# Will this change to a Trainium2 kernel pass its check?

The kernel runs 3 model parts in a row (pythia1b, helium, granmoe) on the 8 cores of one Trainium2 chip. It is written with Tile and Bass and kept as a source tree under src/, which a build step joins into one file. The check builds it, runs it in the instruction-level simulator with the race detector on, and compares the outputs with a reference. The source before the change passes.

## The change

~~~diff
--- a/src/schedule.py
+++ b/src/schedule.py
@@ -75,32 +75,26 @@
         down.tiles(k, s, LATE, EVEN)
     k.x.scatter_parts(p.recv[LATE][0][:], p.part[LATE][0][:])
     with Section(k) as s:
-        load_behind(k, s, down.tiles(k, s, LATE, ODD[:4]), 0)
-        down.tiles(k, s, LATE, ODD[4:])
+        down.tiles(k, s, LATE, ODD)
     k.x.scatter_parts(p.recv[LATE][1][:], p.part[LATE][1][:])
-def load_behind(k, s, mark, i):
-    wait(k.nc.sync, mark)
-    k.stream.run(s, helium_load.gate_up(k, 1)[i:i + 1])
 def late_exchange(k):
     p = k.py
     with Section(k) as s:
         up.tiles(k, s, EARLY, (0,))
         wait(k.nc.vector, k.mark["hid", EARLY, 0])
         fold.tile_on_dve(k, s, LATE, 0)
-        up.tiles(k, s, EARLY, (1,))
-        load_behind(k, s, (k.pe, k.pe.n), 1)
-        up.tiles(k, s, EARLY, (2,))
+        up.tiles(k, s, EARLY, (1, 2))
         fold.tile_on_dve(k, s, LATE, 1)
         up.tiles(k, s, EARLY, (3, 4))
-        load_behind(k, s, (k.pe, k.pe.n), 2)
     for j in range(2):
         k.x.gather_tiles(p.y[j][:], p.own[LATE][j][:])
 def helium(k):
     p = k.py
     with Section(k) as s:
         last = [(f, *up.product(k, s, EARLY, f)) for f in (5, 6, 7)]
-        load_behind(k, s, last[-1][-1], 3)
         up.finish(k, s, EARLY, *last[0])
+        wait(k.nc.sync, last[-1][-1])
+        k.stream.run(s, helium_load.gate_up(k, 1))
         gains = helium_norm.gains(k, s, 0)
         for one in last[1:]:
             up.finish(k, s, EARLY, *one)
@@ -120,6 +114,7 @@
         keys.pad(k, s)
         k.stream.run(s, granmoe_load.cache(k, "v"))
     with Section(k) as s:
+        down.tiles(k, s, EARLY, EVEN[:4])
         helium_down.tiles(k, s, range(8))
     k.x.scatter_parts(k.he.recv[0][:], k.he.part[0][:])
     with Section(k) as s:
@@ -128,21 +123,21 @@
 def granmoe(k):
     p, he = k.py, k.he
     with Section(k) as s:
-        down.tiles(k, s, EARLY, EVEN[:2])
+        down.tiles(k, s, EARLY, EVEN[4:6])
         helium_fold.tile(k, s, 0)
     k.x.send(k.gr.y1[:], he.own[0][:, LAST], repeat="R p t -> S p R t")
     k.x.scatter_parts(he.recv[1][:], he.part[1][:])
     with Section(k) as s:
         k.nc.scalar.preload_act_table(ACT.Sqrt)
-        down.tiles(k, s, EARLY, EVEN[2:6])
+        down.tiles(k, s, EARLY, EVEN[6:])
+        down.tiles(k, s, EARLY, ODD[:1])
         h, squared = granmoe_norm.rows(k, s)
         root = granmoe_norm.root(k, s, squared)
         there = granmoe_project.emit(k, s, h, root)
-        down.tiles(k, s, EARLY, EVEN[6:])
     k.x.scatter_parts(p.recv[EARLY][0][:], p.part[EARLY][0][:])
     with Section(k) as s:
+        down.tiles(k, s, EARLY, ODD[1:2])
         new, _ = granmoe_project.turn(k, s, there)
-        down.tiles(k, s, EARLY, ODD[:2])
         folded = helium_fold.tile_on_dve(k, s, 1)
         down.tiles(k, s, EARLY, ODD[2:4])
         rows.turn(k, s, he.own, (0, 1), he.rows, he.rows[:, :, :, 0], folded)
~~~

## Review

The diff removes load_behind, moves the helium gate_up(k, 1) loads to one point in helium(), and shifts down.tiles calls of EARLY tiles ahead of the helium down tiles. What do the surrounding lines of src/schedule.py run up to the first hunk, and which sections and marks enclose them?

~~~text
$ cat -n src/schedule.py | sed -n '1,80p'
1	from src.common import rows, setup, warm
2	from src.common.exchange import Exchange
3	from src.common.kernel import Kernel
4	from src.common.names import ACT, ENG
5	from src.common.order import Section, wait
6	from src.granmoe import keys, load as granmoe_load, mix as granmoe_mix, norm as granmoe_norm, output, project as granmoe_project
7	from src.granmoe import rotation, scores as granmoe_scores
8	from src.granmoe.plan import Plan as GranmoePlan
9	from src.helium import down as helium_down, fold as helium_fold, gate, load as helium_load, norm as helium_norm
10	from src.helium.config import LAST
11	from src.helium.plan import Plan as HeliumPlan
12	from src.pythia1b import down, fold, load, mix, norm, project, scores, tables, up
13	from src.pythia1b.config import EARLY, LATE
14	from src.pythia1b.plan import Plan as PythiaPlan
15	EVEN, ODD = range(0, 16, 2), range(1, 16, 2)
16	def run(tc, ins, outs):
17	    k = Kernel(tc, ins, outs)
18	    setup.place(k)
19	    k.py, k.he, k.gr = PythiaPlan(k), HeliumPlan(k), GranmoePlan(k)
20	    targets = [*k.py.recv[LATE], *k.py.recv[EARLY], *k.py.y, k.gr.y1, *k.he.recv, k.gr.recv, k.he.rows, *k.py.rows[EARLY]]
21	    with tc.manual_schedule():
22	        setup.early(k)
23	        first_loads(k)
24	        k.x = Exchange(k, [t[:] for t in targets] + [k.py.late_rows[:, :, :, :]], 17)
25	        first_rows(k)
26	        attention_and_late_rows(k)
27	        late_exchange(k)
28	        helium(k)
29	        granmoe(k)
30	        ends(k)
31	        k.x.close()
32	    k.arena.close()
33	def first_loads(k):
34	    with Section(k) as s:
35	        load.rows(k, s)
36	        k.nc.scalar.preload_act_table(ACT.Sqrt)
37	        k.stream.batch(s, k.small[5], load.angles(k) + granmoe_load.angles(k), k.nc.scalar)
38	        k.stream.batch(s, k.small[0], k.vectors[0].loads(), k.nc.sync)
39	        k.stream.batch(s, k.small[1], k.vectors[1].loads(), k.nc.sync)
40	        wait(k.nc.gpsimd, k.mark["x", 2])
41	        s.frees(k.pool.up(k.nc.gpsimd.memset(k.py.seen[:], 0.0)), k.py.seen)
42	def first_rows(k):
43	    load.own_columns(k)
44	    with Section(k) as s:
45	        for name, marks in zip(("w_k", "w_q", "w_v"), (k.stream.run(s, w) for w in load.projections(k))):
46	            for i, mark in enumerate(marks):
47	                k.mark[name, i] = mark
48	        k.stream.run(s, load.weights(k))
49	        vectors, more = norm.emit(k, s)
50	        project.emit(k, s, vectors, more)
51	def attention_and_late_rows(k):
52	    p = k.py
53	    with Section(k) as s:
54	        k.stream.run(s, helium_load.gate_up(k, 0) + granmoe_load.projections(k))
55	        rest = scores.emit(k, s)
56	        up.tiles(k, s, LATE, (0,))
57	        project.turn_values(k, s)
58	        for one in rest:
59	            scores.divide(k, s, *one)
60	        up.tiles(k, s, LATE, (1, 2))
61	        mix.turn(k, s, LATE)
62	        up.tiles(k, s, LATE, (3,))
63	        mix.values(k, s, LATE)
64	        up.tiles(k, s, LATE, (4,))
65	        mix.turn(k, s, EARLY)
66	        up.tiles(k, s, LATE, (5,))
67	        mix.values(k, s, EARLY)
68	        up.tiles(k, s, LATE, (6, 7))
69	        s.frees(k.mark["scores"], p.q, p.k)
70	    with Section(k) as s:
71	        tables.residual(k, s)
72	        rotation.spread(k, s)
73	    rotation.emit(k)
74	    with Section(k) as s:
75	        down.tiles(k, s, LATE, EVEN)
76	    k.x.scatter_parts(p.recv[LATE][0][:], p.part[LATE][0][:])
77	    with Section(k) as s:
78	        load_behind(k, s, down.tiles(k, s, LATE, ODD[:4]), 0)
79	        down.tiles(k, s, LATE, ODD[4:])
80	    k.x.scatter_parts(p.recv[LATE][1][:], p.part[LATE][1][:])
~~~

Lines 1-80 show sections and the removed load_behind at line 78; lines after 80 were not shown. Continuing from the diff's later hunks: in which order do helium() and granmoe() put the loads, scatters, and tiles before the change?

~~~text
$ cat -n src/schedule.py | sed -n '80,159p'
80	    k.x.scatter_parts(p.recv[LATE][1][:], p.part[LATE][1][:])
81	def load_behind(k, s, mark, i):
82	    wait(k.nc.sync, mark)
83	    k.stream.run(s, helium_load.gate_up(k, 1)[i:i + 1])
84	def late_exchange(k):
85	    p = k.py
86	    with Section(k) as s:
87	        up.tiles(k, s, EARLY, (0,))
88	        wait(k.nc.vector, k.mark["hid", EARLY, 0])
89	        fold.tile_on_dve(k, s, LATE, 0)
90	        up.tiles(k, s, EARLY, (1,))
91	        load_behind(k, s, (k.pe, k.pe.n), 1)
92	        up.tiles(k, s, EARLY, (2,))
93	        fold.tile_on_dve(k, s, LATE, 1)
94	        up.tiles(k, s, EARLY, (3, 4))
95	        load_behind(k, s, (k.pe, k.pe.n), 2)
96	    for j in range(2):
97	        k.x.gather_tiles(p.y[j][:], p.own[LATE][j][:])
98	def helium(k):
99	    p = k.py
100	    with Section(k) as s:
101	        last = [(f, *up.product(k, s, EARLY, f)) for f in (5, 6, 7)]
102	        load_behind(k, s, last[-1][-1], 3)
103	        up.finish(k, s, EARLY, *last[0])
104	        gains = helium_norm.gains(k, s, 0)
105	        for one in last[1:]:
106	            up.finish(k, s, EARLY, *one)
107	        k.nc.scalar.preload_act_table(ACT.Sqrt)
108	        gains += helium_norm.gains(k, s, 1)
109	        total = helium_norm.squares(k, s)
110	        first = [gate.first_products(k, s, gains), *(gate.products(k, s, f) for f in (1, 2))]
111	        rows.turn(k, s, p.own[LATE], (0, 1), p.rows[LATE], p.rows[LATE][:, :, 0])
112	        root = helium_norm.root(k, s, total)
113	        for f, made in enumerate(first):
114	            gate.finish(k, s, f, *made, root)
115	        gate.tiles(k, s, (3,), root)
116	        k.stream.run(s, helium_load.down(k) + granmoe_load.output(k) + granmoe_load.cache(k, "k"))
117	    rows.send(k, p.late_rows, p.rows[LATE])
118	    with Section(k) as s:
119	        gate.tiles(k, s, (4, 5, 6), root)
120	        keys.pad(k, s)
121	        k.stream.run(s, granmoe_load.cache(k, "v"))
122	    with Section(k) as s:
123	        helium_down.tiles(k, s, range(8))
124	    k.x.scatter_parts(k.he.recv[0][:], k.he.part[0][:])
125	    with Section(k) as s:
126	        helium_down.tiles(k, s, range(8, 16))
127	        output.zeros(k, s)
128	def granmoe(k):
129	    p, he = k.py, k.he
130	    with Section(k) as s:
131	        down.tiles(k, s, EARLY, EVEN[:2])
132	        helium_fold.tile(k, s, 0)
133	    k.x.send(k.gr.y1[:], he.own[0][:, LAST], repeat="R p t -> S p R t")
134	    k.x.scatter_parts(he.recv[1][:], he.part[1][:])
135	    with Section(k) as s:
136	        k.nc.scalar.preload_act_table(ACT.Sqrt)
137	        down.tiles(k, s, EARLY, EVEN[2:6])
138	        h, squared = granmoe_norm.rows(k, s)
139	        root = granmoe_norm.root(k, s, squared)
140	        there = granmoe_project.emit(k, s, h, root)
141	        down.tiles(k, s, EARLY, EVEN[6:])
142	    k.x.scatter_parts(p.recv[EARLY][0][:], p.part[EARLY][0][:])
143	    with Section(k) as s:
144	        new, _ = granmoe_project.turn(k, s, there)
145	        down.tiles(k, s, EARLY, ODD[:2])
146	        folded = helium_fold.tile_on_dve(k, s, 1)
147	        down.tiles(k, s, EARLY, ODD[2:4])
148	        rows.turn(k, s, he.own, (0, 1), he.rows, he.rows[:, :, :, 0], folded)
149	        helium_fold.arrived(k, s)
150	    rows.send_tiles(k, he.rows)
151	    with Section(k) as s:
152	        down.tiles(k, s, EARLY, ODD[4:])
153	        folded = fold.tile_on_dve(k, s, EARLY, 0)
154	    k.x.scatter_parts(p.recv[EARLY][1][:], p.part[EARLY][1][:])
155	    with Section(k) as s:
156	        turned = keys.pairs(k, s, range(12))
157	        wait(k.nc.sync, turned[5])
158	        rows.turn(k, s, p.own[EARLY], (0,), p.rows[EARLY][0], p.rows[EARLY][0][:, :, 0], folded)
159	        there = granmoe_scores.emit(k, s, turned)
~~~

Lines 98-154 show the order before the change; by the diff, EVEN[:4] of EARLY now runs before helium_down.tiles(range(8)), and ODD[:1] before the scatter at line 142. Which weights, part tiles, PSUM banks and marks does down.tiles, imported at line 12 from src.pythia1b, take and release?

~~~text
$ cat -n src/pythia1b/down.py | sed -n '1,70p'
1	from src.common import evacuate, matmul
2	from src.common.names import P
3	from src.pythia1b.config import FF_TILES, HALF, HEAD_TILES
4	def tile(k, s, half, d, engine):
5	    nc, p = k.nc, k.py
6	    bank = k.banks.next(s)
7	    cols = slice(d * P, (d + 1) * P)
8	    pairs = [(p.w_o[:, m, cols], p.mix[half][:, m, :]) for m in range(HEAD_TILES)]
9	    pairs += [(p.w_down[f // 2][:, f % 2, cols], p.hid[half][f][:]) for f in range(FF_TILES)]
10	    done = matmul.group(k, bank, bank.f[:, 0:HALF], pairs)
11	    there = evacuate.copy(k, engine or (nc.scalar if d // 2 % 2 else nc.vector), bank, done, p.part[half][d % 2][:, d // 2, :], bank.f[:, 0:HALF])
12	    s.frees(there, p.part[half][d % 2])
13	    k.mark["down"] = there
14	    return done
15	def tiles(k, s, half, which, engine=None):
16	    p = k.py
17	    for d in which:
18	        done = tile(k, s, half, d, engine)
19	    s.frees(done, p.w_o, *p.w_down, p.mix[half], *p.hid[half])
20	    return done
~~~

down.py lines 6-13 take a bank, copy into p.part[half][d % 2] and overwrite k.mark["down"]; line 19 frees w_o, w_down, mix and hid. Following PythiaPlan from schedule.py line 14: where do part, hid, w_down, w_o and mix lie, and who shares those bytes?

~~~text
$ cat -n src/pythia1b/plan.py | sed -n '1,60p'
1	from src.common.names import BF, F32, P
2	from src.pythia1b.config import FF_TILES, HALF, K, Q, ROWS
3	class Plan:
4	    def __init__(self, k):
5	        a = k.arena.place
6	        self.w_k = a("early", 0, "w_k", [P, K, 256], BF, (0, 2))
7	        self.w_q = a("early", 8192, "w_q", [P, K, 256], BF, (0, 2))
8	        self.w_v = a("early", 16384, "w_v", [P, K, 256], BF, (0, 2))
9	        self.x = [a("early", 24576 + 4096 * i, f"x{i}", [P, 2048], BF, (0, 1)) for i in range(3)]
10	        self.xt = a("early", 36864, "xt", [P, K, ROWS], BF, (1, 2))
11	        self.ha = a("early", 49152, "ha", [P, K, ROWS + 2], BF, (1, 2))
12	        self.hm = a("hm", 0, "hm", [P, K, ROWS + 2], BF, (1, 6))
13	        self.w_o = a("mlp", 0, "w_o", [P, 2, 2048], BF, (0, 10))
14	        self.w_up = [a("mlp", 8192 * (1 + i), f"w_up{i}", [P, 4, 1024], BF, (0, 6)) for i in range(4)]
15	        self.w_down = [a("mlp", 8192 * (5 + i), f"w_down{i}", [P, 2, 2048], BF, (0, 10)) for i in range(4)]
16	        self.stats = a("att", 14208, "stats", [P, 2, 4, 6], F32, (1, 2))
17	        self.sums = a("att", 14400, "sums", [P, 2], F32, (1, 2))
18	        self.junk = a("att", 5376, "junk", [P, 2048], BF, (1, 1))
19	        self.mv = a("att", 14496, "mv", [P, 2, 3], F32, (1, 2))
20	        self.var = a("att", 14528, "var", [P, 2, 2], F32, (1, 2))
21	        self.split = a("att", 14560, "split", [P, 2, 2, 3], BF, (1, 2))
22	        self.mean = a("part", 6144, "mean_bc", [P, ROWS], F32, (2, 8))
23	        self.root = a("part", 7680, "root_bc", [P, ROWS], F32, (2, 8))
24	        self.tmp = [a("part", 9216 + 1536 * i, f"tmp{i}", [P, ROWS], F32, (2, 2)) for i in range(2)]
25	        self.pre = [a("part", 9216 + 768 * i, f"pre{i}", [P, HALF], F32, (3, 8)) for i in range(4)]
26	        self.folded = a("const", 1632, "folded", [P, 14, 2], F32, (2, 6))
27	        self.up_bias = a("const", 1760, "up_bias", [P, FF_TILES, 2], F32, (2, 6))
28	        self.soft = a("const", 1536, "soft", [Q, 4, 4], F32, (3, 4))
29	        self.bias = a("const", 1600, "bias_od", [P, 2], F32, (0, 11))
30	        self.xc = a("att", 2304, "xc", [P, 3, 256], BF, (1, 6))
31	        self.angle_rows = a("att", 1536, "angle_rows", [Q, 2, P], BF, (0, 1))
32	        self.angles = a("part", 2048, "angles", [Q, 4, 4, 32], BF, (0, 2))
33	        self.xct = a("att", 0, "xct", [P, 2, ROWS], BF, (0, 11))
34	        self.cos = a("att", 3840, "cos", [64, ROWS], BF, (0, 2))
35	        self.sin = a("att", 4608, "sin", [64, ROWS], BF, (0, 2))
36	        self.k = a("att", 5376, "k", [P, 2, ROWS], BF, (2, 4))
37	        self.q = a("att", 6912, "q", [P, 2, ROWS], BF, (2, 4))
38	        self.v = a("att", 8448, "v", [P, 3, 256], BF, (2, 4))
39	        self.vt = a("part", 0, "vt", [P, 2, ROWS], BF, (2, 4))
40	        self.turn = a("att", 9984, "turn", [64, 2, ROWS], F32, (2, 2))
41	        self.p = [a("att", 9984 + 768 * i, f"p{i}", [Q, ROWS], BF, (3, 4)) for i in range(4)]
42	        self.pt = [a("att", 3840, "pt_early", [P, 2, HALF], BF, (4, 4)), a("att", 13056, "pt_late", [P, 3, HALF], BF, (4, 4))]
43	        self.mix = [a("att", 1536, "mix_early", [P, 2, HALF], BF, (4, 10)), a("att", 4608, "mix_late", [P, 2, HALF], BF, (4, 5))]
44	        self.hid = [[a("hid", 3072 * (1 - h) + 384 * f, f"hid{h}{f}", [P, HALF], BF, (4, 5) if h else (6, 10)) for f in range(FF_TILES)] for h in range(2)]
45	        self.part = [[a("part", 3072 * j, f"part{h}{j}", [P, 8, HALF], BF, (5, 6) if h else (10, 11)) for j in range(2)] for h in range(2)]
46	        self.recv = [None, [a("late", 3072 * j, f"recv1{j}", [P, 8, HALF], BF, (0, 6)) for j in range(2)]]
47	        self.recv[0] = [a(*at, f"recv0{j}", [P, 8, HALF], BF, life) for j, (at, life) in enumerate(((("att", 2304), (7, 11)), (("mlp", 24576), (10, 11))))]
48	        self.y = [a("late", 6144 + 3072 * j, f"y{j}", [P, 8, HALF], BF, (0, 10)) for j in range(2)]
49	        self.own = [[a("small", 6144 + 768 * (1 - h) + 384 * j, f"own{h}{j}", [P, HALF], BF, (5, 11)) for j in range(2)] for h in range(2)]
50	        self.seen = a("const", 1824, "seen", [1, 16], BF, (0, 1))
51	        self.acc = [a("early", 29824, "acc0", [P, 4, HALF], F32, (10, 10)), a("early", 56320, "acc1", [P, 4, HALF], F32, (6, 6))]
52	        self.rows = [[a("mlp", 16384 + 4096 * j, f"rows0{j}", [Q, 2, 8, P], BF, (10, 11)) for j in range(2)], a("small", 8448, "rows1", [Q, 2, 1, 256], BF, (6, 11))]
53	        self.late_rows = k.nc.dram_tensor("late_rows", [Q, 2, 8, 256], BF)
~~~

The diff calls helium_load.gate_up(k, 1) and helium_down; schedule.py line 11 imports HeliumPlan. Where do the helium weight tiles, part and hid lie, and is any placed on bytes that a pythia tile must first release?

~~~text
$ cat -n src/helium/plan.py | sed -n '1,60p'
1	from src.common.names import BF, F32, P
2	from src.helium.config import FF, K, PARTS, ROWS
3	class Plan:
4	    def __init__(self, k):
5	        a = k.arena.place
6	        self.w_gate = [a("early", at, f"w_gate{i}", [P, K, PARTS[i][1]], BF, (3, 8)) for i, at in enumerate((0, 32768))]
7	        self.w_up = [a("early", at, f"h_w_up{i}", [P, K, PARTS[i][1]], BF, (3, 8)) for i, at in enumerate((16384, 44544))]
8	        self.w_down = [a("mlp", 8192 * (1 + i), f"h_w_down{i}", [P, 2, 2048], BF, (8, 9)) for i in range(3)]
9	        self.w_down.append(a("mlp", 32768, "h_w_down3", [P, 1, 2048], BF, (8, 9)))
10	        self.g = [a("early", 56320 + 768 * i, f"g{i}", [P, ROWS], F32, (8, 8)) for i in range(2)]
11	        self.u = [a("early", 57856 + 768 * i, f"u{i}", [P, ROWS], F32, (8, 8)) for i in range(2)]
12	        self.root = a("early", 59392, "root", [P, ROWS], F32, (8, 8))
13	        self.sq = [a("att", 11520 + 1536 * i, f"sq{i}", [P, 4, ROWS], BF, (8, 8)) for i in range(2)]
14	        self.acc = [a("part", 0 + 1536 * i, f"h_acc{i}", [P, 2, ROWS], F32, (8, 8)) for i in range(2)]
15	        self.sums = a("small", 11008, "h_sums", [P, ROWS], BF, (8, 8))
16	        self.seen = a("small", 9472, "h_seen", [1, 16], BF, (10, 10))
17	        self.h = [a("att", 5376 + 3072 * j, f"h{j}", [P, 8, ROWS], BF, (8, 8)) for j in range(2)]
18	        self.hid = [a("hid", 384 * f, f"h_hid{f}", [P, ROWS], BF, (8, 9)) for f in range(len(FF))]
19	        self.part = [a("part", 6144 + 3072 * j, f"h_part{j}", [P, 8, ROWS], BF, (9, 10)) for j in range(2)]
20	        self.recv = [a("late", 3072 * j, f"h_recv{j}", [P, 8, ROWS], BF, (9, 11)) for j in range(2)]
21	        self.own = [a("small", 7680 + 384 * j, f"h_own{j}", [P, ROWS], BF, (10, 11)) for j in range(2)]
22	        self.rows = a("mlp", 8192, "h_rows", [96, 2, 2, 8, P], BF, (10, 11))
~~~

Both plans show pythia part[EARLY] 0 at offset 0 of region part with life (10, 11), and h_acc0 and h_acc1 at offsets 0 and 1536 there with life (8, 8); the helium weights gate and up 1 lie at 32768 and 44544 of early. How does Section, imported from src.common.order at schedule.py line 5, order an early write of part against a free of h_acc, and how does wait act on an engine?

~~~text
$ cat -n src/common/order.py | sed -n '1,70p'
1	class Count:
2	    def __init__(self, tc, name):
3	        self.name, self.sem = name, tc.alloc_semaphore(name)
4	        self.n = 0
5	        self.entry = 0
6	        self.seen = {}
7	    def up(self, inst, after=None, by=1):
8	        if after is not None and after[1] > after[0].entry:
9	            inst.wait_op(after[0].sem, after[1] - after[0].entry, "sem-ge")
10	        inst.then_inc(self.sem, by)
11	        self.n += by
12	        return self, self.n
13	def flat(marks):
14	    for mark in marks:
15	        if isinstance(mark, list):
16	            yield from flat(mark)
17	        elif mark is not None:
18	            yield mark
19	def wait(engine, *marks):
20	    for mark in flat(marks):
21	        count, value = mark
22	        if value > count.entry and value > count.seen.get(engine, 0):
23	            engine.wait_ge(count.sem, value - count.entry)
24	            count.seen[engine] = value
25	class Section:
26	    def __init__(self, k):
27	        self.k, self.done, self.last, self.constants = k, {}, {}, {}
28	    def __enter__(self):
29	        for count in self.k.counts:
30	            count.entry = count.n
31	            count.seen = {}
32	        self.guard = self.k.tc.tile_critical(done=self.done)
33	        self.guard.__enter__()
34	        self.banks = {}
35	        self.k.section = self
36	        return self
37	    def frees(self, mark, *tensors):
38	        count, value = mark
39	        assert value > count.entry, "a mark from before this section"
40	        for t in tensors:
41	            before = self.last.get((t.name, count.name))
42	            self.last[t.name, count.name] = (count, max(value, before[1] if before else 0), t)
43	    def __exit__(self, *exc):
44	        if exc[0] is None:
45	            for bank in self.banks.values():
46	                for mark in flat([bank.free]):
47	                    if mark[1] > mark[0].entry:
48	                        self.frees(mark, bank.tensor)
49	            for count, value, t in self.last.values():
50	                self.done.setdefault((count.sem, value - count.entry), []).append(t[:])
51	            for count in self.k.counts:
52	                if count.n > count.entry:
53	                    self.done.setdefault((count.sem, count.n - count.entry), [])
54	            if self.done:
55	                self.done[next(iter(self.done))].extend(t[:] for t in self.constants.values())
56	            self.k.section = None
57	        return self.guard.__exit__(*exc)
~~~

The same plans leave open how the loads of gate_up(k, 1) are queued. The diff replaces four k.stream.run calls by one of all pieces; what does run in src/common do per load: which queue, which semaphore, how many slots, and which earlier load does it wait for?

~~~text
$ cat -n src/common/stream.py | sed -n '1,60p'
1	from src.common.order import Count, wait
2	LANES = 8
3	class Stream:
4	    def __init__(self, k):
5	        self.nc = k.nc
6	        self.lanes = [Count(k.tc, f"lane{i}") for i in range(LANES)]
7	        self.last = [None] * LANES
8	        self.turn = 0
9	    def load(self, s, tensor, dst, src, queue=None):
10	        i = self.turn % LANES
11	        self.turn += 1
12	        queue = queue or self.nc.sync
13	        wait(queue, self.last[i])
14	        self.last[i] = self.lanes[i].up(queue.dma_start(out=dst, in_=src), by=16)
15	        s.frees(self.last[i], tensor)
16	        return self.last[i]
17	    def batch(self, s, count, loads, queue):
18	        for _, dst, src in loads:
19	            mark = count.up(queue.dma_start(out=dst, in_=src), by=16)
20	        s.frees(mark, *(tensor for tensor, _, _ in loads))
21	        return mark
22	    def run(self, s, loads):
23	        return [self.load(s, tensor, dst, src) for tensor, dst, src in loads]
~~~

order.py shows frees at section exit and wait skipping marks from before the section; stream.py lines 10-11 rotate eight lanes. Arena behaviour was not shown. The pythia plan puts EARLY part in region part from life 10, yet it is now written in the section at schedule.py 122. Which other tensors in src lie in that region, and where are Arena.place and the banks' next defined?

~~~text
$ grep -rnE '"part"|def place|def next|class |def gate_up|w_gate\[|h_w_up|he\.w_up|PARTS|FF =|he\.acc' src
src/common/arena.py:12:    "part": 12288,
src/common/arena.py:15:class Arena:
src/common/arena.py:28:    def place(self, region, at, name, shape, dtype, phases):
src/common/banks.py:2:class Bank:
src/common/banks.py:8:class Banks:
src/common/banks.py:12:    def next(self, section):
src/common/stream.py:3:class Stream:
src/common/order.py:1:class Count:
src/common/order.py:25:class Section:
src/common/setup.py:5:def place(k):
src/common/vectors.py:6:class Vectors:
src/common/vectors.py:13:        self.rows = place("part" if self.quad else "const", 0 if self.quad else at, "rows_" + set_name, shape, BF, (0, 1))
src/common/exchange.py:6:class Exchange:
src/common/kernel.py:6:class Kernel:
src/pythia1b/plan.py:3:class Plan:
src/pythia1b/plan.py:22:        self.mean = a("part", 6144, "mean_bc", [P, ROWS], F32, (2, 8))
src/pythia1b/plan.py:23:        self.root = a("part", 7680, "root_bc", [P, ROWS], F32, (2, 8))
src/pythia1b/plan.py:24:        self.tmp = [a("part", 9216 + 1536 * i, f"tmp{i}", [P, ROWS], F32, (2, 2)) for i in range(2)]
src/pythia1b/plan.py:25:        self.pre = [a("part", 9216 + 768 * i, f"pre{i}", [P, HALF], F32, (3, 8)) for i in range(4)]
src/pythia1b/plan.py:32:        self.angles = a("part", 2048, "angles", [Q, 4, 4, 32], BF, (0, 2))
src/pythia1b/plan.py:39:        self.vt = a("part", 0, "vt", [P, 2, ROWS], BF, (2, 4))
src/pythia1b/plan.py:45:        self.part = [[a("part", 3072 * j, f"part{h}{j}", [P, 8, HALF], BF, (5, 6) if h else (10, 11)) for j in range(2)] for h in range(2)]
src/granmoe/plan.py:3:class Plan:
src/build.py:43:class Module:
src/build.py:112:            self.edit(n.lineno, line.index(n.name.encode(), line.index(b"class " if isinstance(n, ast.ClassDef) else b"def ", n.col_offset) + 4), n.name, self.prefix + n.name)
src/build.py:181:    def place(name):
src/helium/config.py:2:FF = [128] * 6 + [112]
src/helium/config.py:3:PARTS = [(0, 512), (512, 368)]
src/helium/gate.py:18:    s.frees(done, p.w_gate[f // 4], p.w_up[f // 4], *p.h)
src/helium/plan.py:2:from src.helium.config import FF, K, PARTS, ROWS
src/helium/plan.py:3:class Plan:
src/helium/plan.py:6:        self.w_gate = [a("early", at, f"w_gate{i}", [P, K, PARTS[i][1]], BF, (3, 8)) for i, at in enumerate((0, 32768))]
src/helium/plan.py:7:        self.w_up = [a("early", at, f"h_w_up{i}", [P, K, PARTS[i][1]], BF, (3, 8)) for i, at in enumerate((16384, 44544))]
src/helium/plan.py:14:        self.acc = [a("part", 0 + 1536 * i, f"h_acc{i}", [P, 2, ROWS], F32, (8, 8)) for i in range(2)]
src/helium/plan.py:19:        self.part = [a("part", 6144 + 3072 * j, f"h_part{j}", [P, 8, ROWS], BF, (9, 10)) for j in range(2)]
src/helium/load.py:2:from src.helium.config import PARTS
src/helium/load.py:5:def gate_up(k, part):
src/helium/load.py:6:    first, n = PARTS[part]
src/helium/load.py:8:    for t, name in ((k.he.w_gate[part], "helium_w_gate"), (k.he.w_up[part], "helium_w_up")):
~~~

The grep lists the literals of region part, Arena.place at arena.py line 28, and gate.py line 18 indexing w_gate by f // 4, so pieces of part 1 are read only for f 4 to 6; how those literals wait for each other was not shown. How does the arena make part00 wait for h_acc0 and h_acc1?

~~~text
$ cat -n src/common/arena.py | sed -n '1,70p'
1	from concourse import mybir
2	from src.common.names import BF, F32
3	REGIONS = {
4	    "const": 2752,
5	    "late": 12288,
6	    "small": 12064,
7	    "mlp": 73728,
8	    "early": 61504,
9	    "hm": 12352,
10	    "att": 14592,
11	    "hid": 6144,
12	    "part": 12288,
13	    "tail": 5120,
14	}
15	class Arena:
16	    def __init__(self, nc):
17	        self.nc = nc
18	        self.base, at = (nc.sbuf_base + 31) // 32 * 32, 0
19	        self.guard = nc.sbuf_tensor("arena", [128, sum(REGIONS.values())], mybir.dt.uint8)
20	        self.guard.__enter__()
21	        self.start = {}
22	        for name, size in REGIONS.items():
23	            self.start[name] = at
24	            at += size
25	        self.placed = []
26	    def close(self):
27	        self.guard.__exit__(None, None, None)
28	    def place(self, region, at, name, shape, dtype, phases):
29	        size = {BF: 2, F32: 4}[dtype]
30	        for n in shape[1:]:
31	            size *= n
32	        assert at % 32 == 0 and at + size <= REGIONS[region], (name, at, size, REGIONS[region])
33	        lo = self.start[region] + at
34	        for other, a, b, life in self.placed:
35	            if lo < b and a < lo + size:
36	                assert phases[0] > life[1] or life[0] > phases[1], f"{name} {phases} meets {other} {life}"
37	        self.placed.append((name, lo, lo + size, phases))
38	        return self.nc.alloc_sbuf_tensor_at(name, shape, dtype, offset=self.base + lo)
~~~

The same grep placed Banks.next at banks.py line 12, and down.py line 6 calls it. How are the PSUM banks handed round and freed, so that EARLY down tiles ahead of helium_down tiles in one section stay ordered against the earlier owner?

~~~text
$ cat -n src/common/banks.py | sed -n '1,40p'
1	from src.common.names import BF, F32, P
2	class Bank:
3	    def __init__(self, nc, i):
4	        self.tensor = nc.alloc_psum_tensor(f"bank{i}", [P, 512], F32)
5	        self.f = self.tensor[:]
6	        self.b = self.tensor[:].bitcast(BF)
7	        self.free = None
8	class Banks:
9	    def __init__(self, nc):
10	        self.ring = [Bank(nc, i) for i in range(8)]
11	        self.turn = 0
12	    def next(self, section):
13	        bank = self.ring[self.turn % 8]
14	        self.turn += 1
15	        section.banks[bank.tensor.name] = bank
16	        return bank
~~~

arena.py lines 34-38 check lives only when placing and give fixed addresses; order between sections was not shown there. banks.py lines 10-16 keep a ring of eight with no wait. down.py line 13 rewrites k.mark["down"], and banks carry free marks. Which lines read that mark, set or wait on bank.free, or take banks.next?

~~~text
$ grep -rnE '"down"|\.free\b|banks\.next|def (group|copy|emit|turn|tile_on_dve|tile|rows|root)\(' src
src/common/evacuate.py:3:def copy(k, engine, bank, ready, out, in_):
src/common/evacuate.py:6:        bank.free = k.act.up(engine.copy(out=out, in_=in_))
src/common/evacuate.py:8:        bank.free = k.dve.up(engine.tensor_copy(out=out, in_=in_))
src/common/evacuate.py:9:    return bank.free
src/common/evacuate.py:13:        bank.free = k.act.up(engine.activation(out=out, in_=in_, func=ACT.Identity, bias=column, scale=1.0))
src/common/evacuate.py:15:        bank.free = k.dve.up(engine.tensor_scalar_add(out, in_, column))
src/common/evacuate.py:16:    return bank.free
src/common/evacuate.py:24:    bank.free = k.dve.up(inst)
src/common/evacuate.py:25:    return bank.free
src/common/evacuate.py:28:    bank.free = k.dve.up(k.nc.vector.tensor_scalar(out=out, in0=in_, scalar1=column, scalar2=factor, op0=ALU.add, op1=ALU.mult))
src/common/evacuate.py:29:    return bank.free
src/common/transpose.py:4:    wait(nc.tensor, bank.free, *marks)
src/common/warm.py:4:    bank = k.banks.next(s)
src/common/warm.py:6:    wait(k.nc.tensor, bank.free)
src/common/warm.py:9:    bank.free = k.pe.up(inst)
src/common/banks.py:7:        self.free = None
src/common/order.py:46:                for mark in flat([bank.free]):
src/common/rows.py:4:def turn(k, s, own, which, rows, out, *marks):
src/common/rows.py:6:    bank = k.banks.next(s)
src/common/rms.py:12:    bank.free = k.act.up(nc.scalar.activation(out=out, in_=sums, func=ACT.Sqrt, bias=eps, scale=1.0 / features))
src/common/rms.py:14:    wait(nc.vector, bank.free)
src/common/vectors.py:23:    def turn(self, s, landed=None):
src/common/vectors.py:25:        bank = k.banks.next(s)
src/common/matmul.py:2:def group(k, bank, out, pairs, *marks):
src/common/matmul.py:4:    wait(nc.tensor, bank.free, *marks)
src/common/softmax.py:12:    bank.free = k.act.up(nc.scalar.activation(out=out, in_=scores, func=ACT.Exp, bias=stat[:, 0:1], scale=scale, accum_out=stat[:, 1:2]))
src/common/softmax.py:13:    return bank.free
src/common/softmax.py:19:def rows(k, bank, ready, scores, out, stat, scale=1.0):
src/pythia1b/down.py:4:def tile(k, s, half, d, engine):
src/pythia1b/down.py:6:    bank = k.banks.next(s)
src/pythia1b/down.py:13:    k.mark["down"] = there
src/pythia1b/mix.py:4:def turn(k, s, half):
src/pythia1b/mix.py:6:    bank = k.banks.next(s)
src/pythia1b/mix.py:25:        bank = k.banks.next(s)
src/pythia1b/norm.py:18:def turn(k, s, i, h, reader):
src/pythia1b/norm.py:20:    bank = k.banks.next(s)
src/pythia1b/norm.py:25:    s.frees(bank.free, p.xt)
src/pythia1b/norm.py:27:def emit(k, s):
src/pythia1b/norm.py:44:def root(k, s, first, last):
src/pythia1b/norm.py:61:        bank = k.banks.next(s)
(113 lines in all)
~~~

evacuate.py lines 6-8 set bank.free after the copy and matmul.py line 4 makes the tensor engine wait for it, so ring reuse inside a section is guarded; the printed 39 of 113 lines did not show readers of k.mark["down"] in granmoe or helium. Which lines in src read that mark, and where else are banks taken?

~~~text
$ grep -rnE 'mark\["down"|banks\.next\(|mark\.get|"gate_up"' src
src/common/warm.py:4:    bank = k.banks.next(s)
src/common/rows.py:6:    bank = k.banks.next(s)
src/common/vectors.py:25:        bank = k.banks.next(s)
src/pythia1b/down.py:6:    bank = k.banks.next(s)
src/pythia1b/down.py:13:    k.mark["down"] = there
src/pythia1b/mix.py:6:    bank = k.banks.next(s)
src/pythia1b/mix.py:25:        bank = k.banks.next(s)
src/pythia1b/norm.py:20:    bank = k.banks.next(s)
src/pythia1b/norm.py:61:        bank = k.banks.next(s)
src/pythia1b/tables.py:6:    bank = k.banks.next(s)
src/pythia1b/tables.py:23:        bank = k.banks.next(s)
src/pythia1b/project.py:18:    banks = [k.banks.next(s) for _ in tiles]
src/pythia1b/project.py:29:    wait(nc.vector, done, k.mark.get(("tmp", slot % 2)))
src/pythia1b/project.py:41:    bank = k.banks.next(s)
src/pythia1b/fold.py:8:    wait(k.nc.vector, k.mark.get("acc"))
src/pythia1b/fold.py:18:    bank = k.banks.next(s)
src/pythia1b/up.py:8:    bank = k.banks.next(s)
src/pythia1b/up.py:22:    m = norm.centre(k, bank, done, HALF, columns(half), pre, kept[:, 0:1], m, k.mark.get(("pre", f % 4)))
src/pythia1b/scores.py:7:    bank = k.banks.next(s)
src/pythia1b/rotary.py:6:    bank = k.banks.next(s)
src/pythia1b/rotary.py:11:    wait(nc.gpsimd, there, angles, k.mark.get("turned"))
src/pythia1b/rotary.py:13:    wait(nc.vector, swapped, angles, k.mark.get("turned"))
src/granmoe/mix.py:8:    bank = k.banks.next(s)
src/granmoe/mix.py:18:    bank = k.banks.next(s)
src/granmoe/norm.py:14:    bank = k.banks.next(s)
src/granmoe/output.py:10:    bank = k.banks.next(s)
src/granmoe/output.py:21:    bank = k.banks.next(s)
src/granmoe/output.py:29:        bank = k.banks.next(s)
src/granmoe/project.py:7:    bank = k.banks.next(s)
src/granmoe/project.py:18:    bank = k.banks.next(s)
src/granmoe/project.py:23:    vbank = k.banks.next(s)
src/granmoe/rotation.py:6:    bank = k.banks.next(s)
src/granmoe/scores.py:6:    bank = k.banks.next(s)
src/granmoe/keys.py:7:    bank = k.banks.next(s)
src/helium/down.py:7:    bank = k.banks.next(s)
src/helium/norm.py:28:    bank = k.banks.next(s)
src/helium/gate.py:11:    bank = k.banks.next(s)
src/helium/gate.py:22:    banks = [k.banks.next(s) for _ in range(2)]
src/helium/gate.py:33:    wait(nc.vector, done, root, k.mark.get(("g", f % 2)))
src/helium/fold.py:17:    bank = k.banks.next(s)
~~~

The grep shows down.py line 13 as the only literal use of k.mark["down"] in src, so no literal reader exists; banks are taken also in granmoe/norm.py, granmoe/project.py and helium/down.py, whose bodies were not read. Overlaps, lanes, gate reads and copies close on printed lines; Tile's ordering between sections and banks held in granmoe stay open, weighed as low. Does the check pass?

## Verdict

1. The change gathers the gate_up(k, 1) loads in helium() behind last[-1][-1] and starts EARLY down tiles before helium_down.
2. Late weights: w_gate1 and h_w_up1 are now loaded wholly in the section from line 100. gate.py line 18 frees them by f // 4; tiles 0 to 3 there use part 0, and tiles 4, 5, 6 run in the next section, line 119. No read precedes the loads inside one section.
3. h_w_down lies over pythia w_up (mlp 8192 on). The sync wait on last[-1][-1] still stands before line 116.
4. Lanes: stream.py lines 13-14 make a load wait for its lane's last one if that was in the same section (order.py line 22); the order of loads is unchanged.
5. part00 (part 0 to 3072) is written before its declared life 10. h_acc0 and h_acc1 lie there with life (8, 8), and h_part starts at 6144, so the section at 122 has no overlap in that region. EARLY hid starts at hid 3072, above h_hid. Ordering after h_acc rests on the boundary between sections, likely by address; the library was not read.
6. Banks: matmul.py line 4 waits for bank.free, set by evacuate.py lines 6-8. Banks held by granmoe norm and project were not read: open, likely harmless, since fewer down tiles separate emit from turn.
7. All EVEN tiles still precede the scatter at line 142. The main risk, step 5, likely holds: passes.

Forecast: passes.

## The check

~~~text
tile_stack_pythia1b_helium_granmoe.py: 49 modules, 1501 lines
Relative error of output 0 in the simulator: 3.685e-03
Relative error of output 1 in the simulator: 4.546e-03
Relative error of output 2 in the simulator: 4.607e-03
1 passed
~~~

## What the pass rests on

The check passed, so the loads at the new place are ordered before their readers. Step 2 of the verdict leaned on the section boundary between the loads and gate tiles 4 to 6. Does helium/gate.py itself wait for the weight loads, or do the loads' marks reach it nowhere?

~~~text
$ cat -n src/helium/gate.py | sed -n '1,60p'
1	from src.common.names import ACT, ALU, P
2	from src.common.order import wait
3	from src.helium.config import FF, K, ROWS
4	ORDER = [2 * r + j for j in range(2) for r in range(8)]
5	def step(k, w, f, out, i):
6	    nc, p, n, c = k.nc, k.he, FF[f], ORDER[i]
7	    weights = w[f // 4][:, c, f % 4 * P:f % 4 * P + n]
8	    return nc.tensor.matmul(out, lhsT=weights, rhs=p.h[c % 2][:, c // 2, :], start=i == 0, stop=i == K - 1)
9	def products(k, s, f):
10	    nc, p, n = k.nc, k.he, FF[f]
11	    bank = k.banks.next(s)
12	    wait(nc.tensor, bank.free)
13	    outs = [bank.f[0:n, 0:ROWS], bank.f[0:n, ROWS:2 * ROWS]]
14	    for w, out in zip((p.w_gate, p.w_up), outs):
15	        for i in range(K):
16	            inst = step(k, w, f, out, i)
17	    done = k.pe.up(inst)
18	    s.frees(done, p.w_gate[f // 4], p.w_up[f // 4], *p.h)
19	    return (bank, bank), outs, done
20	def first_products(k, s, gains):
21	    nc, p = k.nc, k.he
22	    banks = [k.banks.next(s) for _ in range(2)]
23	    wait(nc.tensor, *(bank.free for bank in banks))
24	    outs = [bank.f[:, 0:ROWS] for bank in banks]
25	    for i in range(K):
26	        wait(nc.tensor, gains[i])
27	        for w, out in zip((p.w_gate, p.w_up), outs):
28	            inst = step(k, w, 0, out, i)
29	    return banks, outs, k.pe.up(inst)
30	def finish(k, s, f, banks, outs, done, root):
31	    nc, p, n = k.nc, k.he, FF[f]
32	    g, u = p.g[f % 2], p.u[f % 2]
33	    wait(nc.vector, done, root, k.mark.get(("g", f % 2)))
34	    banks[0].free = k.dve.up(nc.vector.tensor_tensor(out=g[0:n], in0=outs[0], in1=p.root[0:n], op=ALU.mult))
35	    wait(nc.scalar, banks[0].free)
36	    b = k.act.up(nc.scalar.activation(out=g[0:n], in_=g[0:n], func=ACT.Silu))
37	    banks[1].free = k.dve.up(nc.vector.tensor_tensor(out=u[0:n], in0=outs[1], in1=p.root[0:n], op=ALU.mult))
38	    wait(nc.vector, b, banks[1].free)
39	    there = k.dve.up(nc.vector.tensor_tensor(out=p.hid[f][0:n], in0=g[0:n], in1=u[0:n], op=ALU.mult))
40	    k.mark["g", f % 2] = there
41	    s.frees(there, p.hid[f], g, u, p.root)
42	    s.frees(b, g)
43	def tiles(k, s, which, root):
44	    for f in which:
45	        finish(k, s, f, *products(k, s, f), root)
~~~

The changed schedule now stands in src. Around the loads in helium(), and in what follows them in that section and the next one: in which section do the gate tiles run?

~~~text
$ cat -n src/schedule.py | sed -n '74,125p'
74	    with Section(k) as s:
75	        down.tiles(k, s, LATE, EVEN)
76	    k.x.scatter_parts(p.recv[LATE][0][:], p.part[LATE][0][:])
77	    with Section(k) as s:
78	        down.tiles(k, s, LATE, ODD)
79	    k.x.scatter_parts(p.recv[LATE][1][:], p.part[LATE][1][:])
80	def late_exchange(k):
81	    p = k.py
82	    with Section(k) as s:
83	        up.tiles(k, s, EARLY, (0,))
84	        wait(k.nc.vector, k.mark["hid", EARLY, 0])
85	        fold.tile_on_dve(k, s, LATE, 0)
86	        up.tiles(k, s, EARLY, (1, 2))
87	        fold.tile_on_dve(k, s, LATE, 1)
88	        up.tiles(k, s, EARLY, (3, 4))
89	    for j in range(2):
90	        k.x.gather_tiles(p.y[j][:], p.own[LATE][j][:])
91	def helium(k):
92	    p = k.py
93	    with Section(k) as s:
94	        last = [(f, *up.product(k, s, EARLY, f)) for f in (5, 6, 7)]
95	        up.finish(k, s, EARLY, *last[0])
96	        wait(k.nc.sync, last[-1][-1])
97	        k.stream.run(s, helium_load.gate_up(k, 1))
98	        gains = helium_norm.gains(k, s, 0)
99	        for one in last[1:]:
100	            up.finish(k, s, EARLY, *one)
101	        k.nc.scalar.preload_act_table(ACT.Sqrt)
102	        gains += helium_norm.gains(k, s, 1)
103	        total = helium_norm.squares(k, s)
104	        first = [gate.first_products(k, s, gains), *(gate.products(k, s, f) for f in (1, 2))]
105	        rows.turn(k, s, p.own[LATE], (0, 1), p.rows[LATE], p.rows[LATE][:, :, 0])
106	        root = helium_norm.root(k, s, total)
107	        for f, made in enumerate(first):
108	            gate.finish(k, s, f, *made, root)
109	        gate.tiles(k, s, (3,), root)
110	        k.stream.run(s, helium_load.down(k) + granmoe_load.output(k) + granmoe_load.cache(k, "k"))
111	    rows.send(k, p.late_rows, p.rows[LATE])
112	    with Section(k) as s:
113	        gate.tiles(k, s, (4, 5, 6), root)
114	        keys.pad(k, s)
115	        k.stream.run(s, granmoe_load.cache(k, "v"))
116	    with Section(k) as s:
117	        down.tiles(k, s, EARLY, EVEN[:4])
118	        helium_down.tiles(k, s, range(8))
119	    k.x.scatter_parts(k.he.recv[0][:], k.he.part[0][:])
120	    with Section(k) as s:
121	        helium_down.tiles(k, s, range(8, 16))
122	        output.zeros(k, s)
123	def granmoe(k):
124	    p, he = k.py, k.he
125	    with Section(k) as s:
~~~

The diff's helium() passes last[-1][-1] from up.product to the sync wait, and the changed code keeps it. What does up.product return last, where does that mark come from, and which weights do its matmuls read?

~~~text
$ cat -n src/pythia1b/up.py | sed -n '1,50p'
1	from src.common import matmul
2	from src.common.names import ACT, ALU, P
3	from src.common.order import wait
4	from src.pythia1b import norm
5	from src.pythia1b.config import HALF, K, LATE, columns
6	def product(k, s, half, f):
7	    p = k.py
8	    bank = k.banks.next(s)
9	    first = columns(half).start
10	    n = HALF + 2 if half == LATE else HALF
11	    pairs = [(p.w_up[c // 4][:, c % 4, f * P:(f + 1) * P], p.hm[:, c, first:first + n]) for c in range(K)]
12	    done = matmul.group(k, bank, bank.f[:, 0:n], pairs)
13	    s.frees(done, p.hm, *p.w_up)
14	    return bank, done
15	def finish(k, s, half, f, bank, done):
16	    nc, p = k.nc, k.py
17	    pre, kept, m = p.pre[f % 4], p.folded[:, 6 + f, :], None
18	    if half == LATE:
19	        wait(nc.vector, done)
20	        m = k.dve.up(nc.vector.tensor_tensor(out=kept, in0=bank.f[:, HALF:HALF + 2], in1=p.up_bias[:, f, :], op=ALU.add))
21	        s.frees(m, p.up_bias)
22	    m = norm.centre(k, bank, done, HALF, columns(half), pre, kept[:, 0:1], m, k.mark.get(("pre", f % 4)))
23	    wait(nc.scalar, m)
24	    there = k.act.up(nc.scalar.activation(out=p.hid[half][f][:], in_=pre[:], func=ACT.Gelu_apprx_tanh, bias=kept[:, 1:2], scale=1.0))
25	    k.mark["hid", half, f] = k.mark["pre", f % 4] = there
26	    s.frees(there, p.hid[half][f], pre, p.folded)
27	    s.frees(m, p.mean, p.root, p.folded)
28	def tiles(k, s, half, which):
29	    for f in which:
30	        finish(k, s, half, f, *product(k, s, half, f))
~~~

gate.py lines 9-19 show products waiting on bank.free alone, with no load mark, and up.py lines 12-14 show the mark of the sync wait coming from matmul.group. So the boundary between lines 109 and 113 is what separates the loads of line 97 from their readers. Does gate tile 4, moved ahead of that boundary, fail?

The change puts all loads of gate_up(k, 1), at line 97, into the section that ends at line 110, and the list of marks that run returns is not kept there. gate.products waits on bank.free and on no load mark, so what orders its matmuls after w_gate1 and h_w_up1 have landed is that tiles 4, 5 and 6 stand in the next section. The patch moves tile 4 beside tile 3, into the loads' own section. Its matmuls then read both tensors with no wait against the DMA writes.

~~~diff
--- a/src/schedule.py
+++ b/src/schedule.py
@@ -106,11 +106,11 @@
         root = helium_norm.root(k, s, total)
         for f, made in enumerate(first):
             gate.finish(k, s, f, *made, root)
-        gate.tiles(k, s, (3,), root)
+        gate.tiles(k, s, (3, 4), root)
         k.stream.run(s, helium_load.down(k) + granmoe_load.output(k) + granmoe_load.cache(k, "k"))
     rows.send(k, p.late_rows, p.rows[LATE])
     with Section(k) as s:
-        gate.tiles(k, s, (4, 5, 6), root)
+        gate.tiles(k, s, (5, 6), root)
         keys.pad(k, s)
         k.stream.run(s, granmoe_load.cache(k, "v"))
     with Section(k) as s:
~~~

Data race: the detector likely reports RaceCondition between a tensor-engine matmul of gate tile 4 and a DMA load into w_gate1 or h_w_up1, since no semaphore orders the two inside that section.

~~~text
tile_stack_pythia1b_helium_granmoe.py: 49 modules, 1501 lines
E   concourse.bass_interp.WorkerRaceCondition: Worker process crashed during simulation: 1 (exit code 1), 2 (exit code 1), 3 (exit code 1), 4 (exit code 1), 5 (exit code 1), 6 (exit code 1), 7 (exit code 1), 8 (exit code 1)
E   Worker 1 raised bass_rust.RaceCondition: Single-core race (core 0)
E   READ(timed_kernel/w_gate1_195) without proper synchronization with prior op WRITE(timed_kernel/w_gate1_195) that updates lane4 to 64, but this READ only waited on lane4 >= 48. The prior op is SDMA packets on HWDGE queue of SP (qSPDynamicHW) engines 0,1,2,3,4,5,6,7,8,9,10,11,12,13,14,15 (#40 on engine 0).
E   Prior Instruction I-1609 :  SP DMACopy wait:S[Pool_88]>=10 out=[dt.bfloat16@timed_kernel/w_gate1_195_set:[[5888, 128], [368, 8], [1, 368]]] in=[dt.bfloat16@helium_w_gate_set+512:[[880, 128], [112640, 8], [1, 368]]] queue=qSPDynamicHW mode=Copy oob_is_err=True cce_op=AluOpType.bypass single_packet=False ant_dge_precooked=True  update:S[lane4]+=16 layer=timed_kernel
E   Current Instruction I-1848 :  PE Matmult out=[dt.float32@bank3_set:[[512, 128], [1, 192]]] in=[dt.bfloat16@timed_kernel/h0_213_set:[[1536, 128], [1, 192]], dt.bfloat16@timed_kernel/w_gate1_195_set:[[5888, 128], [1, 128]]] start_tensor_calc=True stop_tensor_calc=False tile_size=(128, 128) tile_position=(0, 0)  layer=timed_kernel
E   Prior WRITE AP: PhysicalAccessPattern(ap=[[5888, 128], [368, 8], [1, 368]], offset=0, dtype=dt.bfloat16, dynamic_ap_info=None, memref='timed_kernel/w_gate1_195', memsetref='timed_kernel/w_gate1_195_set', shape_register=None, bass_ap=None)
E   Current READ AP: PhysicalAccessPattern(ap=[[5888, 128], [1, 128]], offset=0, dtype=dt.bfloat16, dynamic_ap_info=None, memref='timed_kernel/w_gate1_195', memsetref='timed_kernel/w_gate1_195_set', shape_register=None, bass_ap=None)
E   Shadow view of prior WRITE:1027
E   Shadow view of current READ:1184
E   Prior Instruction Traceback:
E     File "test_sim_stack_pythia1b_helium_granmoe.py", line 1161, in test_tile_stack_pythia1b_helium_granmoe
E       _rtest()
E     File "test_sim_stack_pythia1b_helium_granmoe.py", line 867, in test_tile_stack_pythia1b_helium_granmoe
E       _ret = tile_stack_pythia1b_helium_granmoe_kernel(tc, ins, outs)
E     File "src/main.py:15, in tile_stack_pythia1b_helium_granmoe_kernel
E       schedule__run(tc, ins, outs)
E     File "src/schedule.py:28, in schedule__run
E       schedule__helium(k)
E     File "src/schedule.py:97, in schedule__helium
E       k.stream.run(s, helium_load__gate_up(k, 1))
E     File "src/common/stream.py:23, in run
E       return [self.load(s, tensor, dst, src) for tensor, dst, src in loads]
E     File "src/common/stream.py:14, in load
E       self.last[i] = self.lanes[i].up(queue.dma_start(out=dst, in_=src), by=16)
E   Current Instruction Traceback:
E     File "test_sim_stack_pythia1b_helium_granmoe.py", line 1161, in test_tile_stack_pythia1b_helium_granmoe
E       _rtest()
E     File "test_sim_stack_pythia1b_helium_granmoe.py", line 867, in test_tile_stack_pythia1b_helium_granmoe
E       _ret = tile_stack_pythia1b_helium_granmoe_kernel(tc, ins, outs)
E     File "src/main.py:15, in tile_stack_pythia1b_helium_granmoe_kernel
E       schedule__run(tc, ins, outs)
E     File "src/schedule.py:28, in schedule__run
E       schedule__helium(k)
E     File "src/schedule.py:109, in schedule__helium
E       helium_gate__tiles(k, s, (3, 4), root)
E     File "src/helium/gate.py:45, in helium_gate__tiles
E       helium_gate__finish(k, s, f, *helium_gate__products(k, s, f), root)
E     File "src/helium/gate.py:16, in helium_gate__products
E       inst = helium_gate__step(k, w, f, out, i)
E     File "src/helium/gate.py:8, in helium_gate__step
E       return nc.tensor.matmul(out, lhsT=weights, rhs=p.h[c % 2][:, c // 2, :], start=i == 0, stop=i == helium_config__K - 1)
E   caused by RuntimeError: in instruction I-1848: OpDebugInfo(OpDebugInfoData { op_name: None, tensorizer_id: None, filename: Some("tile_stack_pythia1b_helium_granmoe.py"), lineno: Some(834), bass_funcname: Some("helium_gate__step"), kernel_name: Some("test_tile_stack_pythia1b_helium_granmoe:timed_kernel"), 
E   (The other workers' errors are in this exception's `raised`, and on stderr.)
1 failed
~~~

## Why

In the changed src/schedule.py the loads of gate_up(k, 1) stand at line 97, and gate tiles 4, 5 and 6, which read w_gate1 and h_w_up1, stand in the next section, at line 113; this version passed. In helium/gate.py, products makes the tensor engine wait for bank.free and takes no load mark. With tile 4 moved into the loads' section, worker 1 raised a RaceCondition: a PE matmul read w_gate1 having waited only for lane4 >= 48, while the load brings lane4 to 64. The runs do not isolate the earlier EARLY down tiles or the sync wait at line 96.

In these runs gate tile 4 held in the section after the last loads of its weights, and raced in the section of those loads, with no wait on their marks.

Read before the verdict: src/schedule.py:1-80, src/schedule.py:80-159, src/pythia1b/down.py:1-70, src/pythia1b/plan.py:1-60, src/helium/plan.py:1-60, src/common/order.py:1-70, src/common/stream.py:1-60, src/common/arena.py:1-70, src/common/banks.py:1-40.
